# Will this change to a Trainium2 kernel pass its check?

The kernel runs 3 model parts in a row (pe, gru, lumina) on the 8 cores of one Trainium2 chip. It is written with Tile and Bass and kept as a source tree under src/, which a build step joins into one file. The check builds it, runs it in the instruction-level simulator with the race detector on, and compares the outputs with a reference. The source before the change passes.

## The change

~~~diff
--- a/src/pe/attention.py
+++ b/src/pe/attention.py
@@ -6,7 +6,8 @@
 BLOCKS = (512, 768, 1024, 0, 256)
 Q, PER = 256, 5
 CHUNKS = ((0, 512), (512, 512), (1024, 256))
-SPREAD = (1, 1, 1, 1, 2)
+SPREAD = ((1, 0), (1, 0), (1, 1), (1, 1), (0, 0))
+AB = ("A", "B")
 def head(h):
     return slice(64 * h, 64 * h + 64)
 def tile(b, i):
@@ -18,14 +19,13 @@
     u = use(p)
     s.mx.wait(nc.tensor, u - 1)
     if p == 0:
-        s.ro.wait(nc.tensor, 5)
         s.ht.wait(nc.tensor, 10)
         s.qb.wait(nc.tensor, 6)
         s.vv.wait(nc.tensor, 5)
-    s.ro.wait(nc.tensor, 6 if b else 5)
+    s.ro.wait(nc.tensor, 12 if b else 10)
     q = slice(128 * tile(b, i), 128 * tile(b, i) + 128)
-    for h in range(2):
-        last = nc.tensor.matmul(a.bank((u + h) % 3, w), lhsT=t["QT"][head(h), q], rhs=t["KT"][head(h), at : at + w], start=True, stop=True)
+    for h, x in enumerate(AB):
+        last = nc.tensor.matmul(a.bank((u + h) % 3, w), lhsT=t["Q" + x][head(h), q], rhs=t["K" + x][head(h), at : at + w], start=True, stop=True)
     s.s.up(last)
 def max_pair(nc, a, t, s, p):
     s.s.wait(nc.vector, p + 1)
@@ -34,36 +34,36 @@
         s.mx.up(attend.maxima(nc, a.bank((use(p) + h) % 3, CHUNKS[p % 3][1]), t["mx"][:, i % 2, h, p % 3 : p % 3 + 1]))
 def negate(nc, t, s, i):
     s.mx.wait(nc.vector, use(3 * i + 2) + 2)
-    out = t["nmx"][:, tile(i // 2, i % 2), :].rearrange("p (x d) -> p x d", x=2)[:, :, 0]
-    s.nm.up(attend.negate(nc, t["mx"][:, i % 2, :, :], out))
+    s.nm.up(attend.negate(nc, t["mx"][:, i % 2, :, :], t["nmx"][:, tile(i // 2, i % 2), :]))
 def turn_maxima(nc, a, t, k, s, b):
     u = use(6 * b + 5) + 2
     s.mx.wait(nc.tensor, u - 2)
     s.nm.wait(nc.tensor, 2 * b + 2)
-    ps = a.bank_bf(u % 3, 256, rows=slice(0, 65))
     for i in range(2):
-        last = nc.tensor.transpose(ps[:, 128 * i : 128 * i + 128], t["nmx"][:, tile(b, i), 0:65], k.ident)
+        for h in range(2):
+            row = slice(64 - 64 * h, 65 - 64 * h)
+            last = nc.tensor.transpose(a.bank_bf(u % 3, 128, rows=row, at=128 * i), t["nmx"][:, tile(b, i), h : h + 1], k.ident)
     s.nt.up(last)
 def store_maxima(nc, a, t, s, b):
     u = use(6 * b + 5) + 2
     s.nt.wait(nc.vector, b + 1)
-    s.mx.up(nc.vector.tensor_copy(t["nmT"][0:65, BLOCKS[b] : BLOCKS[b] + Q], a.bank_bf(u % 3, 256, rows=slice(0, 65))))
+    s.fr.wait(nc.vector, 6)
+    for h, x in enumerate(AB):
+        row = slice(64 - 64 * h, 65 - 64 * h)
+        last = nc.vector.tensor_copy(t["Q" + x][row, BLOCKS[b] : BLOCKS[b] + Q], a.bank_bf(u % 3, 256, rows=row))
+    s.mx.up(last)
 def scores(nc, a, t, s, n):
     b, pair = n // PER, 4 + 2 * (n % 2)
     s.mx.wait(nc.tensor, use(6 * b + 5) + 3)
     s.ex.wait(nc.tensor, n - 1)
     if n == 0:
         s.t1.wait(nc.tensor, 6)
+        s.fr.wait(nc.tensor, 6)
     q = slice(BLOCKS[b], BLOCKS[b] + Q)
     for kt in range(2):
         j = 2 * (n % PER) + kt
-        keys = slice(128 * j, 128 * j + 128)
-        for h in range(2):
-            nc.tensor.matmul(a.bank(pair + h, Q, at=Q * kt), lhsT=t["KT"][head(h), keys], rhs=t["QT"][head(h), q], start=kt == 0, stop=False, skip_group_check=True)
-    for h in range(2):
-        r = slice(64 * h, 64 * h + 1)
-        both = t["nmT"][r, q].unsqueeze(1).broadcast_to([1, 2, Q])
-        last = nc.tensor.matmul(a.bank(pair + h).rearrange("p (n q) -> p n q", n=2), lhsT=t["ones"][r, :], rhs=both, start=False, stop=True, skip_group_check=True)
+        for h, x in enumerate(AB):
+            last = nc.tensor.matmul(a.bank(pair + h, Q, at=Q * kt), lhsT=t["K" + x][:, 128 * j : 128 * j + 128], rhs=t["Q" + x][:, q], start=True, stop=True)
     s.st2.up(last)
 def exponentials(nc, a, t, s, n):
     s.st2.wait(nc.scalar, n + 1)
@@ -103,19 +103,21 @@
         s.nd.up(attend.weigh(nc, out, cut(ps), cut(rc)))
 def programs(nc, a, t, k, s):
     n_blocks = len(BLOCKS)
-    for p in range(6):
-        score_pair(nc, a, t, s, p)
+    pairs = iter(range(6 * n_blocks))
+    for _ in range(6):
+        score_pair(nc, a, t, s, next(pairs))
         warm(nc, a, t, 3)
     turn_maxima(nc, a, t, k, s, 0)
     scores(nc, a, t, s, 0)
     for n in range(PER * n_blocks):
-        b, p = n // PER, 6 * (n // PER + 1) + sum(SPREAD[: n % PER])
-        if n + 1 < PER * n_blocks and (n + 1) % PER:
+        b, (before, behind) = n // PER, SPREAD[n % PER]
+        if (n + 1) % PER:
             scores(nc, a, t, s, n + 1)
-        if b + 1 < n_blocks:
-            for x in range(SPREAD[n % PER]):
-                score_pair(nc, a, t, s, p + x)
+        if b + 1 < n_blocks and before:
+            score_pair(nc, a, t, s, next(pairs))
         weigh(nc, a, t, s, n)
+        if b + 1 < n_blocks and behind:
+            score_pair(nc, a, t, s, next(pairs))
         if n % PER == PER - 1 and b + 1 < n_blocks:
             turn_maxima(nc, a, t, k, s, b + 1)
             scores(nc, a, t, s, n + 1)
@@ -128,10 +130,9 @@
             max_pair(nc, a, t, s, p)
             if p % 6 == 3:
                 negate(nc, t, s, 2 * b)
-            if p % 6 == 0 and b > 1:
-                divide(nc, a, t, s, b - 2)
         negate(nc, t, s, 2 * b + 1)
         store_maxima(nc, a, t, s, b)
-    divide(nc, a, t, s, n_blocks - 2)
+        if b:
+            divide(nc, a, t, s, b - 1)
     divide(nc, a, t, s, n_blocks - 1)
 
--- a/src/pe/front.py
+++ b/src/pe/front.py
@@ -13,7 +13,7 @@
         yield step[0], int(step[1:] or 0)
 def section(tc, a, t, k, ins, stream):
     nc = tc.nc
-    s = sems(tc, "pf", "vt vec bm be ws st ag ve rs hr tr ht cd ct cs pj qb rt t1 ro pv vv s mx nm nt st2 ex po ln rc nd pp wo fin")
+    s = sems(tc, "pf", "vt vec bm be ws st ag ve rs hr tr ht cd ct cs pj qb rt t1 qc ro fr pv vv s mx nm nt st2 ex po ln rc nd pp wo fin")
     done = {}
     a.used.clear()
     with tc.tile_critical(name="pe_front", done=done):
@@ -22,6 +22,7 @@
         tk |= load.second(nc, t, ins, stream, tk)
         for i in range(c.TILES):
             ln_a.rstd(nc, t, k, s, i)
+        qkv.frame(nc, t, s)
         for op, i in steps(PE):
             if op == "T":
                 ln_a.transpose(nc, a, t, k, s, i)
@@ -67,7 +68,7 @@
                 qkv.combine(nc, a, t, s, UNIT[op.upper()](i))
         attention.programs(nc, a, t, k, s)
         s.vv.wait(nc.sync, 5)
-        s.ro.wait(nc.sync, 6)
+        s.ro.wait(nc.sync, 12)
         tk["w_down"] = load.down(nc, t, ins, stream, 1)
         tk |= l_load.modulation(nc, t, ins, stream)
         proj.fold_scale(nc, t, s, stream, tk)
--- a/src/pe/plan.py
+++ b/src/pe/plan.py
@@ -25,15 +25,16 @@
     "tiny": ("D", 3840, (128, 4), F32),
     "cosT": ("D", 4096, (128, 1280), BF),
     "sinT": ("D", 6656, (128, 1280), BF),
-    "QT": ("D", 9216, (128, 1280), BF),
-    "KT": ("D", 11776, (128, 1280), BF),
+    "QA": ("D", 9216, (128, 1280), BF),
+    "QB": ("D", 11776, (128, 1280), BF),
+    "KA": ("D", 28160, (128, 1280), BF),
+    "KB": ("D", 61440, (128, 1280), BF),
     "V": ("D", 14336, (128, 10, 192), BF),
     "bvrow": ("D", 18176, (1, 128), BF),
     "bvraw": ("D", 18432, (1, 128), BF),
     "rope_tmp": ("D", 32768, (128, 2, 512), BF),
     "PT": ("D", 19456, (128, 3, 1024), BF),
-    "nmx": ("D", 25600, (128, 10, 128), BF),
-    "nmT": ("D", 28160, (128, 1280), BF),
+    "nmx": ("D", 25600, (128, 10, 2), BF),
     "rc": ("D", 30720, (128, 2, 256), F32),
     "send_g": ("D", 34816, (128, 8, 96), BF),
     "send_e": ("D", 36352, (128, 8, 64), BF),
--- a/src/pe/proj.py
+++ b/src/pe/proj.py
@@ -5,7 +5,8 @@
 def bc(t, own, j):
     return t["bc_" + own][0 : OWN[own], j, :]
 def fold_scale(nc, t, s, stream, tk):
-    s.ro.wait(nc.gpsimd, 6)
+    s.ro.wait(nc.gpsimd, 12)
+    s.fr.wait(nc.gpsimd, 6)
     stream.need(nc.gpsimd, tk["bc"][0])
     for ch in range(c.K):
         stream.need(nc.gpsimd, tk["w_o"][ch // 4])
--- a/src/pe/qkv.py
+++ b/src/pe/qkv.py
@@ -5,7 +5,13 @@
 ALU = mybir.AluOpType
 def unit(m):
     at, n = c.GROUPS[m // 2]
-    return (0 if m % 2 else 1), at, n, ("QT" if m % 2 else "KT")
+    return (0 if m % 2 else 1), at, n, ("QA", "QB") if m % 2 else ("KA", "KB")
+def frame(nc, t, s):
+    s.rs.wait(nc.gpsimd, c.TILES)
+    jobs = [(name, slice(half, half + 64), 0.0) for name, half in (("QA", 64), ("QB", 0), ("KA", 64), ("KB", 0))]
+    for name, rows, value in jobs + [("KA", slice(64, 65), 1.0), ("KB", slice(0, 1), 1.0)]:
+        s.fr.wait(nc.gpsimd, s.fr.n)
+        s.fr.up(nc.gpsimd.memset(t[name][rows, :], value))
 def duplicate(nc, t, s, stream, tk, j):
     for ticket in tk["cs"][3 * j : 3 * j + 3]:
         stream.need(nc.scalar, ticket)
@@ -45,16 +51,17 @@
     s.t1.wait(nc.tensor, m - 1)
     s.rt.up(nc.tensor.matmul(a.bank(4 + m % 2, n), lhsT=k.rot, rhs=t["qk0"][:, col, at : at + n], start=True, stop=True))
 def combine(nc, a, t, s, m):
-    col, at, n, out = unit(m)
+    col, at, n, names = unit(m)
     cols = slice(at, at + n)
-    tmp, dst = t["rope_tmp"][:, m % 2, 0:n], t[out][:, cols]
+    q, tmp = t["qk0"][:, col, cols], t["rope_tmp"][:, m % 2, 0:n]
     s.cs.wait(nc.vector, 6)
-    s.qb.wait(nc.vector, m + 1)
-    nc.vector.tensor_tensor(out=dst, in0=t["qk0"][:, col, cols], in1=t["cosT"][:, cols], op=ALU.mult)
     s.rt.wait(nc.vector, m + 1)
     s.t1.up(nc.vector.tensor_tensor(out=tmp, in0=a.bank(4 + m % 2, n), in1=t["sinT"][:, cols], op=ALU.mult))
-    s.t1.wait(nc.vector, m + 1)
-    s.ro.up(nc.vector.tensor_tensor(out=dst, in0=dst, in1=tmp, op=ALU.add))
+    s.qc.up(nc.vector.tensor_tensor(out=q, in0=q, in1=t["cosT"][:, cols], op=ALU.mult))
+    s.qc.wait(nc.vector, m + 1)
+    for h, name in enumerate(names):
+        rows = slice(64 * h, 64 * h + 64)
+        s.ro.up(nc.vector.tensor_tensor(out=t[name][rows, cols], in0=q[rows], in1=tmp[rows], op=ALU.add))
 def values(nc, a, t, s, v):
     s.ws.wait(nc.tensor, 8)
     s.ht.wait(nc.tensor, 2 * v + 2)
--- a/src/schedule.py
+++ b/src/schedule.py
@@ -25,8 +25,8 @@
     k = Consts(tc, a)
     t = a.place(PE_PLAN)
     a.place(LUMINA_EARLY)
-    for name, value in (("ones", 1.0), ("nmx", 0.0), ("V", 1.0)):
-        nc.vector.memset(t[name][:], value)
+    nc.vector.memset(t["ones"][:, :], 1.0)
+    nc.vector.memset(t["V"][:, :, 64:128], 1.0)
     k.early(nc)
     stream = Stream(tc)
     tk = front.section(tc, a, t, k, ins, stream)
~~~

## Review

The diff moves QB, KA and KB to offsets 11776, 28160 and 61440 of area D in src/pe/plan.py and drops nmT and the wide nmx. Which other tiles of the plan lie over those bytes, and how are areas laid out in this file?

~~~text
$ cat -n src/pe/plan.py | sed -n '1,80p'
1	from src.common.arena import BF, F32
2	PLAN = {
3	    "x": ("A", 0, (128, 10, 1024), BF),
4	    "hT": ("A", 20480, (128, 8, 1280), BF),
5	    "wraw": ("A", 40960, (128, 3, 8, 128), BF),
6	    "wqkv": ("A", 47104, (128, 3, 8, 128), BF),
7	    "hrow0": ("A", 53248, (128, 1024), BF),
8	    "hrow1": ("A", 55296, (128, 1024), BF),
9	    "hrow2": ("D", 30720, (128, 1024), BF),
10	    "qk0": ("A", 57344, (128, 2, 1280), BF),
11	    "csrow": ("A", 62464, (128, 2, 10, 32), BF),
12	    "w_down": ("A", 0, (128, 32, 1024), BF),
13	    "w_up": ("B", 0, (128, 8, 4096), BF),
14	    "w_o": ("C", 0, (128, 8, 1024), BF),
15	    "csdup": ("D", 19456, (128, 2, 10, 128), BF),
16	    "vec": ("D", 3136, (128, 48), F32),
17	    "gain": ("D", 3328, (128, 8), F32),
18	    "bqk": ("D", 3872, (128, 2), BF),
19	    "gb_a": ("D", 3424, (128, 2, 8), BF),
20	    "mv": ("D", 3456, (128, 16, 2), F32),
21	    "rs": ("D", 3584, (128, 16), F32),
22	    "beff": ("D", 3648, (128, 4), F32),
23	    "raw": ("D", 3680, (128, 2, 12), F32),
24	    "mx": ("D", 3776, (128, 2, 2, 3), F32),
25	    "tiny": ("D", 3840, (128, 4), F32),
26	    "cosT": ("D", 4096, (128, 1280), BF),
27	    "sinT": ("D", 6656, (128, 1280), BF),
28	    "QT": ("D", 9216, (128, 1280), BF),
29	    "KT": ("D", 11776, (128, 1280), BF),
30	    "V": ("D", 14336, (128, 10, 192), BF),
31	    "bvrow": ("D", 18176, (1, 128), BF),
32	    "bvraw": ("D", 18432, (1, 128), BF),
33	    "rope_tmp": ("D", 32768, (128, 2, 512), BF),
34	    "PT": ("D", 19456, (128, 3, 1024), BF),
35	    "nmx": ("D", 25600, (128, 10, 128), BF),
36	    "nmT": ("D", 28160, (128, 1280), BF),
37	    "rc": ("D", 30720, (128, 2, 256), F32),
38	    "send_g": ("D", 34816, (128, 8, 96), BF),
39	    "send_e": ("D", 36352, (128, 8, 64), BF),
40	    "recv_g": ("D", 37376, (128, 8, 96), BF),
41	    "recv_e": ("D", 38912, (128, 8, 64), BF),
42	    "xo_g": ("D", 39936, (96, 1024), BF),
43	    "xo_e": ("D", 41984, (128, 512), BF),
44	    "bc_g": ("D", 43008, (128, 4, 1024), BF),
45	    "bc_e": ("D", 51200, (128, 4, 512), BF),
46	    "xb_g": ("D", 55296, (96, 1024), F32),
47	    "xb_e": ("D", 59392, (128, 512), F32),
48	    "h2T": ("D", 61440, (128, 8, 160), BF),
49	    "ones": ("D", 64000, (128, 128), BF),
50	    "vrow": ("D", 64256, (48, 128), BF),
51	    "hid": ("D", 4096, (128, 32, 160), BF),
52	    "bb_g": ("D", 19456, (96, 1024), F32),
53	    "bb_e": ("D", 23552, (128, 512), F32),
54	    "h2_g": ("D", 25600, (96, 1024), BF),
55	    "h2_e": ("D", 27648, (128, 512), BF),
56	    "y_g": ("D", 28672, (96, 1024), BF),
57	    "y_e": ("D", 30720, (128, 512), BF),
58	}
~~~

In plan.py KA takes D 28160 to 30720, once nmT, ahead of hrow2; KB takes D 61440 to 64000, exactly h2T. Open: leftover names QT, KT, nmT; the semaphores rs, fr, qc, ro; LUMINA_EARLY over D; unset V and nmx columns. Where does src/ name these?

~~~text
$ grep -rnE '"(QT|KT|nmT|nmx|h2T|rope_tmp|hrow2|ones|qk0)"|s\.(rs|fr|qc|ro)\b|LUMINA_EARLY' src
src/pe/proj.py:8:    s.ro.wait(nc.gpsimd, 6)
src/pe/mlp.py:21:        last = pe.matmul(ps, lhsT=t["w_up"][:, ch, 128 * m : 128 * m + 128], rhs=t["h2T"][:, ch, :], start=ch == 0, stop=ch == c.K - 1)
src/pe/front.py:70:        s.ro.wait(nc.sync, 6)
src/pe/plan.py:9:    "hrow2": ("D", 30720, (128, 1024), BF),
src/pe/plan.py:10:    "qk0": ("A", 57344, (128, 2, 1280), BF),
src/pe/plan.py:28:    "QT": ("D", 9216, (128, 1280), BF),
src/pe/plan.py:29:    "KT": ("D", 11776, (128, 1280), BF),
src/pe/plan.py:33:    "rope_tmp": ("D", 32768, (128, 2, 512), BF),
src/pe/plan.py:35:    "nmx": ("D", 25600, (128, 10, 128), BF),
src/pe/plan.py:36:    "nmT": ("D", 28160, (128, 1280), BF),
src/pe/plan.py:48:    "h2T": ("D", 61440, (128, 8, 160), BF),
src/pe/plan.py:49:    "ones": ("D", 64000, (128, 128), BF),
src/pe/ln_m.py:43:    s.rs.up(norm.rstd(nc, mv(t, own)[:, 1:2], rs(t, own), k.mhalf[0 : OWN[own], 0:1], c.EPS, s.ve, 1.0 if own == "g" else -1.0))
src/pe/ln_m.py:45:    s.rs.wait(nc.vector, 1 if own == "g" else 2)
src/pe/ln_m.py:75:            scale(nc, t, s, eng, ch, t["h2T"][:, ch, 0:96], a.bank_bf(4 + ch // 5, 96, at=128 * (ch % 5)))
src/pe/ln_m.py:80:                scale(nc, t, s, eng, 4 * f + j, t["h2T"][:, 4 * f + j, 96:160], a.bank_bf(3 - j // 2, 64, at=128 * (j % 2) + 64 * f))
src/pe/ln_a.py:20:    s.bm.up(pe.matmul(row, lhsT=t["ones"][0:1, 0:1], rhs=t["bvraw"][:, :], start=False, stop=True))
src/pe/ln_a.py:48:    s.rs.up(norm.rstd(nc, t["mv"][:, i, 1:2], t["rs"][:, i : i + 1], k.mhalf[:, 0:1], c.EPS, s.ve))
src/pe/ln_a.py:50:    s.rs.wait(nc.vector, i + 1)
src/pe/attention.py:21:        s.ro.wait(nc.tensor, 5)
src/pe/attention.py:25:    s.ro.wait(nc.tensor, 6 if b else 5)
src/pe/attention.py:28:        last = nc.tensor.matmul(a.bank((u + h) % 3, w), lhsT=t["QT"][head(h), q], rhs=t["KT"][head(h), at : at + w], start=True, stop=True)
src/pe/attention.py:37:    out = t["nmx"][:, tile(i // 2, i % 2), :].rearrange("p (x d) -> p x d", x=2)[:, :, 0]
src/pe/attention.py:45:        last = nc.tensor.transpose(ps[:, 128 * i : 128 * i + 128], t["nmx"][:, tile(b, i), 0:65], k.ident)
src/pe/attention.py:50:    s.mx.up(nc.vector.tensor_copy(t["nmT"][0:65, BLOCKS[b] : BLOCKS[b] + Q], a.bank_bf(u % 3, 256, rows=slice(0, 65))))
src/pe/attention.py:62:            nc.tensor.matmul(a.bank(pair + h, Q, at=Q * kt), lhsT=t["KT"][head(h), keys], rhs=t["QT"][head(h), q], start=kt == 0, stop=False, skip_group_check=True)
src/pe/attention.py:65:        both = t["nmT"][r, q].unsqueeze(1).broadcast_to([1, 2, Q])
src/pe/attention.py:66:        last = nc.tensor.matmul(a.bank(pair + h).rearrange("p (n q) -> p n q", n=2), lhsT=t["ones"][r, :], rhs=both, start=False, stop=True, skip_group_check=True)
src/pe/qkv.py:8:    return (0 if m % 2 else 1), at, n, ("QT" if m % 2 else "KT")
src/pe/qkv.py:40:    s.qb.up(nc.scalar.activation(t["qk0"][:, col, at : at + n], a.bank(2 + m % 2, n), AF.Identity, bias=t["beff"][:, col : col + 1]))
src/pe/qkv.py:46:    s.rt.up(nc.tensor.matmul(a.bank(4 + m % 2, n), lhsT=k.rot, rhs=t["qk0"][:, col, at : at + n], start=True, stop=True))
src/pe/qkv.py:50:    tmp, dst = t["rope_tmp"][:, m % 2, 0:n], t[out][:, cols]
src/pe/qkv.py:53:    nc.vector.tensor_tensor(out=dst, in0=t["qk0"][:, col, cols], in1=t["cosT"][:, cols], op=ALU.mult)
src/pe/qkv.py:57:    s.ro.up(nc.vector.tensor_tensor(out=dst, in0=dst, in1=tmp, op=ALU.add))
src/pe/qkv.py:67:        last = nc.tensor.matmul(ps, lhsT=t["ones"][0:1, :], rhs=t["bvrow"][:, :], start=False, stop=True)
src/gru/recur.py:14:        nc.tensor.matmul(rz, lhsT=t["ones"][0:1, 0:32], rhs=b_rz, start=True, stop=False)
src/gru/recur.py:15:        nc.tensor.matmul(nx, lhsT=t["ones"][0:1, 0:32], rhs=b_n, start=True, stop=False)
src/schedule.py:16:from src.lumina.plan import EARLY as LUMINA_EARLY
src/schedule.py:27:    a.place(LUMINA_EARLY)
src/schedule.py:28:    for name, value in (("ones", 1.0), ("nmx", 0.0), ("V", 1.0)):
(43 lines in all)
~~~

The 40 printed lines of 43 name QT, KT, nmT and nmx in plan.py, attention.py, qkv.py and schedule.py:28 alone, h2T among others in ln_m.py:75 and 80, and rs incremented at ln_a.py:48. Pair and divide order changed too: what do weigh, exponentials, divide and programs wait for in attention.py?

~~~text
$ cat -n src/pe/attention.py | sed -n '56,135p'
56	        s.t1.wait(nc.tensor, 6)
57	    q = slice(BLOCKS[b], BLOCKS[b] + Q)
58	    for kt in range(2):
59	        j = 2 * (n % PER) + kt
60	        keys = slice(128 * j, 128 * j + 128)
61	        for h in range(2):
62	            nc.tensor.matmul(a.bank(pair + h, Q, at=Q * kt), lhsT=t["KT"][head(h), keys], rhs=t["QT"][head(h), q], start=kt == 0, stop=False, skip_group_check=True)
63	    for h in range(2):
64	        r = slice(64 * h, 64 * h + 1)
65	        both = t["nmT"][r, q].unsqueeze(1).broadcast_to([1, 2, Q])
66	        last = nc.tensor.matmul(a.bank(pair + h).rearrange("p (n q) -> p n q", n=2), lhsT=t["ones"][r, :], rhs=both, start=False, stop=True, skip_group_check=True)
67	    s.st2.up(last)
68	def exponentials(nc, a, t, s, n):
69	    s.st2.wait(nc.scalar, n + 1)
70	    s.po.wait(nc.scalar, n - 2)
71	    s.ex.up(nc.scalar.activation(t["PT"][:, n % 3, :], a.bank(4 + 2 * (n % 2), 1024), AF.Exp, scale=c.SCALE))
72	def weigh(nc, a, t, s, n):
73	    b = n // PER
74	    s.ex.wait(nc.tensor, n + 1)
75	    if n % PER == 0:
76	        s.nd.wait(nc.tensor, 2 * b)
77	    for kt in range(2):
78	        j = 2 * (n % PER) + kt
79	        for h in range(2):
80	            last = nc.tensor.matmul(a.bank(3, Q, at=Q * h), lhsT=t["V"][:, j, 64 * h : 64 * h + 128], rhs=t["PT"][:, n % 3, 512 * h + Q * kt : 512 * h + Q * kt + Q],
81	                                    start=j == 0 and h == 0, stop=j == c.TILES - 1, skip_group_check=True)
82	    s.po.up(last)
83	def invert(nc, a, t, s, b):
84	    s.po.wait(nc.scalar, PER * b + PER)
85	    s.nd.wait(nc.scalar, 2 * b - 2)
86	    rc = t["rc"][:, b % 2, :]
87	    for h in range(2):
88	        s.ln.up(attend.log_sums(nc, a.bank(3, Q, rows=head(1 - h), at=Q * h), rc[head(h)]))
89	    s.ln.wait(nc.scalar, 2 * b + 2)
90	    s.rc.up(attend.inverse(nc, rc))
91	def divide(nc, a, t, s, b):
92	    s.rc.wait(nc.vector, b + 1)
93	    at = BLOCKS[b]
94	    for h in range(2):
95	        ps, rc = a.bank(3, Q, rows=head(h), at=Q * h), t["rc"][head(h), b % 2, :]
96	        if at < c.FIRST:
97	            out = t["send_e"][head(h), at // 64 : at // 64 + 4, :]
98	            cut = lambda x: x.rearrange("p (r i) -> p r i", r=4)
99	        else:
100	            step = (at - c.FIRST) // 128
101	            out = t["send_g"][head(h), :, :].rearrange("p r (t i) -> p t r i", t=6)[:, step : step + 2, :, :]
102	            cut = lambda x: x.rearrange("p (t r i) -> p t r i", t=2, r=8)
103	        s.nd.up(attend.weigh(nc, out, cut(ps), cut(rc)))
104	def programs(nc, a, t, k, s):
105	    n_blocks = len(BLOCKS)
106	    for p in range(6):
107	        score_pair(nc, a, t, s, p)
108	        warm(nc, a, t, 3)
109	    turn_maxima(nc, a, t, k, s, 0)
110	    scores(nc, a, t, s, 0)
111	    for n in range(PER * n_blocks):
112	        b, p = n // PER, 6 * (n // PER + 1) + sum(SPREAD[: n % PER])
113	        if n + 1 < PER * n_blocks and (n + 1) % PER:
114	            scores(nc, a, t, s, n + 1)
115	        if b + 1 < n_blocks:
116	            for x in range(SPREAD[n % PER]):
117	                score_pair(nc, a, t, s, p + x)
118	        weigh(nc, a, t, s, n)
119	        if n % PER == PER - 1 and b + 1 < n_blocks:
120	            turn_maxima(nc, a, t, k, s, b + 1)
121	            scores(nc, a, t, s, n + 1)
122	    for n in range(PER * n_blocks):
123	        exponentials(nc, a, t, s, n)
124	        if n % PER == PER - 1:
125	            invert(nc, a, t, s, n // PER)
126	    for b in range(n_blocks):
127	        for p in range(6 * b, 6 * b + 6):
128	            max_pair(nc, a, t, s, p)
129	            if p % 6 == 3:
130	                negate(nc, t, s, 2 * b)
131	            if p % 6 == 0 and b > 1:
132	                divide(nc, a, t, s, b - 2)
133	        negate(nc, t, s, 2 * b + 1)
134	        store_maxima(nc, a, t, s, b)
135	    divide(nc, a, t, s, n_blocks - 2)
~~~

The diff puts divide(b-1) behind store_maxima(b), where the printed lines have divide(b-2) after a block's first max_pair; weigh's nd.wait(2b) stands behind turn_maxima(b), so no wait looks circular so far. The diff calls qkv.frame in src/pe/front.py after ln_a.rstd. What is emitted before and after it there?

~~~text
$ cat -n src/pe/front.py | sed -n '1,80p'
1	from src.common.sems import sems
2	from src.common.warm import warm
3	from src.lumina import load as l_load
4	from src.pe import attention, ln_a, load, proj, qkv
5	from src.pe import config as c
6	PE = """H12 T0 H3 T1 H2 B K0 T2 Q0 T3 V0 c0 c1 T4 c2 V1 c3 T5 c4 c5 K1 k0 T6 Q1 q0 T7 V2 k1 T8 q1 V3 T9 K2 Q2
7	        k2 V4 q2"""
8	ACT = "W T0 T1 B K0 D0 T2 Q0 D1 T3 V0 c0 c1 T4 c2 V1 c3 T5 c4 c5 K1 T6 Q1 T7 V2 T8 V3 T9 K2 Q2 V4"
9	DVE = "S0 G0 S1 N0 G1 A W S2 N1 G2 S3 N2 G3 S4 N3 G4 S5 N4 G5 S6 N5 G6 S7 N6 G7 S8 N7 G8 S9 N8 G9 k0 q0 N9 k1 q1 k2 q2"
10	UNIT = {"K": lambda g: 2 * g, "Q": lambda g: 2 * g + 1}
11	def steps(order):
12	    for step in order.split():
13	        yield step[0], int(step[1:] or 0)
14	def section(tc, a, t, k, ins, stream):
15	    nc = tc.nc
16	    s = sems(tc, "pf", "vt vec bm be ws st ag ve rs hr tr ht cd ct cs pj qb rt t1 ro pv vv s mx nm nt st2 ex po ln rc nd pp wo fin")
17	    done = {}
18	    a.used.clear()
19	    with tc.tile_critical(name="pe_front", done=done):
20	        tk = load.first(nc, t, ins, stream)
21	        nc.scalar.preload_act_table_set("natural_log_exp_and_others")
22	        tk |= load.second(nc, t, ins, stream, tk)
23	        for i in range(c.TILES):
24	            ln_a.rstd(nc, t, k, s, i)
25	        for op, i in steps(PE):
26	            if op == "T":
27	                ln_a.transpose(nc, a, t, k, s, i)
28	            elif op == "B":
29	                ln_a.biases(nc, a, t, s, stream, tk)
30	            elif op == "H":
31	                warm(nc, a, t, i, 6)
32	            elif op == "c":
33	                qkv.table_block(nc, a, t, k, s, i)
34	            elif op == "V":
35	                qkv.values(nc, a, t, s, i)
36	            elif op in "KQ":
37	                qkv.project(nc, a, t, s, UNIT[op](i))
38	            else:
39	                qkv.rotate(nc, a, t, k, s, UNIT[op.upper()](i))
40	        for op, i in steps(ACT):
41	            if op == "D":
42	                qkv.duplicate(nc, t, s, stream, tk, i)
43	            elif op == "W":
44	                ln_a.scale_weights(nc, t, s, stream, tk, nc.scalar, range(3))
45	            elif op == "T":
46	                ln_a.evacuate(nc, a, t, s, i)
47	            elif op == "B":
48	                ln_a.store_biases(nc, a, t, s, stream, tk)
49	            elif op == "c":
50	                qkv.store_block(nc, a, t, s, i)
51	            elif op == "V":
52	                qkv.store_values(nc, a, t, s, i)
53	            else:
54	                qkv.add_bias(nc, a, t, s, UNIT[op](i))
55	        for op, i in steps(DVE):
56	            if op == "S":
57	                ln_a.stats(nc, t, s, stream, tk, i)
58	            elif op == "G":
59	                ln_a.aggregate(nc, t, s, i)
60	            elif op == "N":
61	                ln_a.normalize(nc, t, s, i)
62	            elif op == "A":
63	                ln_a.gain(nc, t, s, stream, tk)
64	            elif op == "W":
65	                ln_a.scale_weights(nc, t, s, stream, tk, nc.vector, range(3, 8))
66	            else:
67	                qkv.combine(nc, a, t, s, UNIT[op.upper()](i))
68	        attention.programs(nc, a, t, k, s)
69	        s.vv.wait(nc.sync, 5)
70	        s.ro.wait(nc.sync, 6)
71	        tk["w_down"] = load.down(nc, t, ins, stream, 1)
72	        tk |= l_load.modulation(nc, t, ins, stream)
73	        proj.fold_scale(nc, t, s, stream, tk)
74	        for eng in (nc.vector, nc.scalar, nc.tensor, nc.gpsimd):
75	            s.fin.up(eng.drain(fusable=True))
76	        done[(s.fin.sem, 4)] = a.touched()
77	    return tk
~~~

front.py lines 23-24 emit the ten ln_a.rstd steps before qkv.frame, and src/pe/ln_a.py:48 increments rs with norm.rstd's return. On which engine is rs raised, and what else in ln_a.py uses gpsimd or D bytes, or could meet frame's memsets?

~~~text
$ cat -n src/pe/ln_a.py | sed -n '1,80p'
1	from concourse import mybir
2	from src.common import norm
3	from src.pe import config as c
4	AF = mybir.ActivationFunctionType
5	ALU = mybir.AluOpType
6	def gain(nc, t, s, stream, tk):
7	    stream.need(nc.vector, tk["gb"][0])
8	    s.vec.up(nc.vector.tensor_copy(t["gain"][:, :], t["gb_a"][:, 0, :]))
9	def biases(nc, a, t, s, stream, tk):
10	    pe = nc.tensor
11	    for ticket in [tk["gb"][1]] + tk["w"] + [tk["bv"]]:
12	        stream.need(pe, ticket)
13	    b_a = t["gb_a"][:, 1, :]
14	    for m in range(2):
15	        for ch in range(c.K):
16	            pe.matmul(a.bank(7, 1, at=m), lhsT=t["wraw"][:, m, ch, :], rhs=b_a[:, ch : ch + 1], start=ch == 0, stop=ch == c.K - 1)
17	    row = a.bank(7, 128, rows=slice(0, 1), at=64)
18	    for ch in range(c.K):
19	        pe.matmul(row, lhsT=b_a[:, ch : ch + 1], rhs=t["wraw"][:, 2, ch, :], start=ch == 0, stop=False)
20	    s.bm.up(pe.matmul(row, lhsT=t["ones"][0:1, 0:1], rhs=t["bvraw"][:, :], start=False, stop=True))
21	def store_biases(nc, a, t, s, stream, tk):
22	    for ticket in tk["bqk"]:
23	        stream.need(nc.scalar, ticket)
24	    s.bm.wait(nc.scalar, 1)
25	    for m in range(2):
26	        s.be.up(nc.scalar.activation(t["beff"][:, m : m + 1], a.bank(7, 1, at=m), AF.Identity, bias=t["bqk"][:, m : m + 1]))
27	    s.be.up(nc.scalar.copy(t["bvrow"][:, :], a.bank(7, 128, rows=slice(0, 1), at=64)))
28	def scale_weights(nc, t, s, stream, tk, eng, chunks):
29	    s.vec.wait(eng, 1)
30	    for ticket in tk["w"]:
31	        stream.need(eng, ticket)
32	    for ch in chunks:
33	        out, w, g = t["wqkv"][:, :, ch, :], t["wraw"][:, :, ch, :], t["gain"][:, ch : ch + 1]
34	        if eng is nc.scalar:
35	            s.ws.up(eng.activation(out, w, AF.Copy, scale=g))
36	        else:
37	            s.ws.up(eng.tensor_scalar(out, w, g, None, ALU.mult))
38	def stats(nc, t, s, stream, tk, i):
39	    stream.need(nc.vector, tk["x", i])
40	    raw = t["raw"][:, i % 2, :]
41	    for j in range(2):
42	        s.st.up(nc.vector.bn_stats(out=raw[:, 6 * j : 6 * j + 6], in_=t["x"][:, i, 512 * j : 512 * j + 512]))
43	def aggregate(nc, t, s, i):
44	    s.st.wait(nc.vector, 2 * i + 2)
45	    s.ag.up(nc.vector.bn_aggr(out=t["mv"][:, i, :], in_=t["raw"][:, i % 2, :]))
46	def rstd(nc, t, k, s, i):
47	    s.ag.wait(nc.gpsimd, i + 1)
48	    s.rs.up(norm.rstd(nc, t["mv"][:, i, 1:2], t["rs"][:, i : i + 1], k.mhalf[:, 0:1], c.EPS, s.ve))
49	def normalize(nc, t, s, i):
50	    s.rs.wait(nc.vector, i + 1)
51	    s.tr.wait(nc.vector, i - 2)
52	    s.hr.up(norm.normalize(nc, t[f"hrow{i % 3}"][:, :], t["x"][:, i, :], t["mv"][:, i, 0:1], t["rs"][:, i : i + 1]))
53	def transpose(nc, a, t, k, s, i):
54	    s.hr.wait(nc.tensor, i + 1)
55	    s.ht.wait(nc.tensor, i - 1)
56	    ps, h = a.bank_bf(i % 2), t[f"hrow{i % 3}"]
57	    for ch in range(c.K):
58	        last = nc.tensor.transpose(ps[:, 128 * ch : 128 * ch + 128], h[:, ch :: c.K], k.ident)
59	    s.tr.up(last)
60	def evacuate(nc, a, t, s, i):
61	    s.tr.wait(nc.scalar, i + 1)
62	    ps = a.bank_bf(i % 2).rearrange("p (c r) -> p c r", c=c.K)
63	    s.ht.up(nc.scalar.copy(t["hT"][:, :, 128 * i : 128 * i + 128], ps))
~~~

ln_a.py:46-48 show gpsimd waiting for ag and rs raised by norm.rstd; hrow2, the third row tile of line 52, ends clear of KA. Open: combine waits for qc but no longer for t1 before reading tmp. What does src/common's rstd show of engines and counts?

~~~text
$ grep -rnE 'nc\.(vector|gpsimd|scalar)\.|^def (rstd|normalize|sems|maxima|negate|weigh)|^class|\.wait\(|\.up\(|def (up|wait|bank|bank_bf|place|early)|self\.n\b|65536|D"|transpose' src/common
src/common/norm.py:4:    return nc.vector.scalar_tensor_tensor(mv[:, 1:2], mv[:, 0:1], mv[:, 0:1], mv[:, 1:2], ALU.mult, ALU.add)
src/common/norm.py:8:    return nc.vector.scalar_tensor_tensor(mv[:, 1:2], mv[:, 0:1], mv[:, 0:1], mv[:, 1:2], ALU.mult, ALU.subtract)
src/common/norm.py:9:def rstd(nc, var, out, mhalf, eps, sem, sign=1.0):
src/common/norm.py:11:        first = nc.gpsimd.tensor_scalar(out, var, eps, None, ALU.add)
src/common/norm.py:13:        first = nc.gpsimd.tensor_scalar(out, var, sign, eps, ALU.mult, ALU.add)
src/common/norm.py:14:    sem.wait(nc.gpsimd, sem.up(first))
src/common/norm.py:15:    return nc.gpsimd.tensor_tensor(out=out, in0=out, in1=mhalf, op=ALU.pow)
src/common/norm.py:16:def normalize(nc, out, x, mean, r):
src/common/norm.py:17:    return nc.vector.tensor_scalar(out, x, mean, r, ALU.subtract, ALU.mult)
src/common/arena.py:5:REGIONS = {"A": (0, 65536), "B": (65536, 65536), "C": (131072, 16384), "D": (147456, 65344)}
src/common/arena.py:8:class Tensors(dict):
src/common/arena.py:15:class Arena:
src/common/arena.py:24:    def place(self, plan):
src/common/arena.py:34:    def bank(self, i, cols=BANK, rows=slice(0, 128), at=0):
src/common/arena.py:39:    def bank_bf(self, i, cols=2 * BANK, rows=slice(0, 128), at=0):
src/common/stream.py:2:class Stream:
src/common/consts.py:8:    "cst": ("D", 0, (128, 5, 128), BF),
src/common/consts.py:9:    "ident32": ("D", 1280, (128, 128), F32),
src/common/consts.py:10:    "gmix": ("D", 1792, (128, 2, 128), F32),
src/common/consts.py:11:    "mhalf": ("D", 2816, (128, 16), F32),
src/common/consts.py:12:    "eps": ("D", 2880, (128, 8), F32),
src/common/consts.py:14:class Consts:
src/common/consts.py:20:        nc.gpsimd.memset(i32[:, :], 0.0)
src/common/consts.py:21:        nc.gpsimd.affine_select(out=i32[:, :], in_=i32[:, :], compare_op=ALU.not_equal, fill=1.0, base=0, pattern=[[-1, 128]], channel_multiplier=1)
src/common/consts.py:22:        nc.vector.tensor_copy(self.ident, i32[:, :])
src/common/consts.py:23:        nc.vector.memset(t["mhalf"][:, :], -0.5)
src/common/consts.py:24:        nc.vector.memset(t["eps"][:, :], 1e-6)
src/common/consts.py:31:    def early(self, nc):
src/common/consts.py:33:        nc.vector.tensor_copy(self.rot[:, 1::2], i32[:, 0::2])
src/common/consts.py:34:        nc.vector.tensor_scalar(self.rot[:, 0::2], i32[:, 1::2], -1.0, None, ALU.mult)
src/common/consts.py:38:            nc.gpsimd.memset(self.head_mean[64 * i : 64 * i + 64, 64 - 64 * i : 128 - 64 * i], 0.0)
src/common/consts.py:39:            nc.gpsimd.memset(self.head_mean[64 * i : 64 * i + 64, 64 * i : 64 * i + 64], 1.0 / 64)
src/common/consts.py:40:        nc.vector.memset(self.pick0[:, 0:32], 0.0)
src/common/consts.py:41:        nc.vector.memset(self.pick1[:, 0:32], 0.0)
src/common/consts.py:44:            nc.vector.tensor_reduce(out=self.pick0[:, 0:16], in_=by16, axis=AX.X, op=ALU.add)
src/common/consts.py:45:            nc.vector.tensor_reduce(out=self.pick1[:, 16:32], in_=by16, axis=AX.X, op=ALU.add)
src/common/consts.py:48:            nc.vector.tensor_reduce(out=mix[:, 0:w], in_=i32[:, :].rearrange("p (j m) -> p m j", j=n), axis=AX.X, op=ALU.add)
src/common/consts.py:49:            nc.vector.tensor_scalar(mix[:, 0:w], mix[:, 0:w], 1.0 / n, None, ALU.mult)
src/common/consts.py:51:                nc.vector.tensor_copy(mix[:, w * j : w * j + w], mix[:, 0:w])
src/common/rope.py:12:    return nc.scalar.copy(dst, csrow[:, j, :, :].unsqueeze(3).broadcast_to([128, n, 32, 2]))
(56 lines in all)
~~~

norm.py:11-15 put rstd on gpsimd, so rs and frame share that engine, and the first instruction's result is awaited there before the second instruction reads it. Open: does a wait for qc also order the earlier tmp write, and store_maxima's first copy, whose only signal is the second's?

~~~text
$ grep -rnE 'in[ -]order|program order|race detector|same engine|same-engine|has_written|pending.zero|zero.region|start=True|pipelin' docs
(library or docs, not printed)
~~~

The grep pointed to docs/trainium-docs/engines/02-vector-engine.md, lines 325-354, on successive vector instructions that no wait separates and on the partition quadrants of their inputs. When does a signal cover earlier instructions, and can combine's half-row adds or store_maxima's one-row copies hang?

~~~text
$ cat -n docs/trainium-docs/engines/02-vector-engine.md | sed -n '313,366p'
(library or docs, not printed)
~~~

Lines 331-350 of that page give a model: a vector instruction with an input that starts in another quadrant than the first input last read from the same memory, where that is known, is held until all vector work before it is done, which fits store_maxima's rows 64 and 0; the two inputs of each of combine's adds share a start quadrant, so neither add begins a hanging pair. Open: turn_maxima's one-row outputs at partition 64. What restricts transpose and matmul outputs?

~~~text
$ grep -rnE 'def (transpose|matmul)\(|tile_position|base_partition\(\) (==|in|%|not)|is_transpose|skip_group_check|has_written|zero_region|pending_zero' lib/concourse/bass.py
(nothing)
~~~

That path gave no line, so the output restriction at partition 64 is still open. Open too: KA and KB against tiles of other plans, LUMINA_EARLY first (src/schedule.py:16 and 27), and who fills V's columns outside 64 to 127. What lies in D from 15000 up, and who names V?

~~~text
$ grep -rnE '\("D", (1[5-9]|2[0-9]|30|5[0-9]|6[0-9])[0-9]{3},|EARLY|t\["V"\]|GROUPS =|def use|return 2 \* p|front\.section' src
src/pe/config.py:9:GROUPS = ((0, 256), (256, 512), (768, 512))
src/pe/plan.py:9:    "hrow2": ("D", 30720, (128, 1024), BF),
src/pe/plan.py:15:    "csdup": ("D", 19456, (128, 2, 10, 128), BF),
src/pe/plan.py:31:    "bvrow": ("D", 18176, (1, 128), BF),
src/pe/plan.py:32:    "bvraw": ("D", 18432, (1, 128), BF),
src/pe/plan.py:34:    "PT": ("D", 19456, (128, 3, 1024), BF),
src/pe/plan.py:35:    "nmx": ("D", 25600, (128, 10, 128), BF),
src/pe/plan.py:36:    "nmT": ("D", 28160, (128, 1280), BF),
src/pe/plan.py:37:    "rc": ("D", 30720, (128, 2, 256), F32),
src/pe/plan.py:45:    "bc_e": ("D", 51200, (128, 4, 512), BF),
src/pe/plan.py:46:    "xb_g": ("D", 55296, (96, 1024), F32),
src/pe/plan.py:47:    "xb_e": ("D", 59392, (128, 512), F32),
src/pe/plan.py:48:    "h2T": ("D", 61440, (128, 8, 160), BF),
src/pe/plan.py:49:    "ones": ("D", 64000, (128, 128), BF),
src/pe/plan.py:50:    "vrow": ("D", 64256, (48, 128), BF),
src/pe/plan.py:52:    "bb_g": ("D", 19456, (96, 1024), F32),
src/pe/plan.py:53:    "bb_e": ("D", 23552, (128, 512), F32),
src/pe/plan.py:54:    "h2_g": ("D", 25600, (96, 1024), BF),
src/pe/plan.py:55:    "h2_e": ("D", 27648, (128, 512), BF),
src/pe/plan.py:56:    "y_g": ("D", 28672, (96, 1024), BF),
src/pe/plan.py:57:    "y_e": ("D", 30720, (128, 512), BF),
src/pe/attention.py:14:def use(p):
src/pe/attention.py:15:    return 2 * p + p // 6
src/pe/attention.py:80:            last = nc.tensor.matmul(a.bank(3, Q, at=Q * h), lhsT=t["V"][:, j, 64 * h : 64 * h + 128], rhs=t["PT"][:, n % 3, 512 * h + Q * kt : 512 * h + Q * kt + Q],
src/pe/qkv.py:71:    out = t["V"][:, 2 * v : 2 * v + 2, :].rearrange("p n (x d) -> p n x d", x=3)[:, :, 0::2, :]
src/gru/plan.py:14:    "gom": ("D", 15744, (96, 256), F32),
src/gru/plan.py:15:    "gb_in": ("D", 16768, (1, 2304), BF),
src/gru/plan.py:16:    "gb_o": ("D", 21376, (64, 768), BF),
src/gru/plan.py:17:    "gb_ol": ("D", 22912, (128, 384), BF),
src/gru/plan.py:18:    "gxl": ("D", 23680, (128, 384), BF),
src/gru/plan.py:19:    "gyl": ("D", 24448, (128, 384), BF),
src/gru/plan.py:20:    "gyp": ("D", 25216, (64, 768), BF),
src/gru/plan.py:21:    "gtr": ("D", 26752, (128, 6, 96), BF),
src/schedule.py:16:from src.lumina.plan import EARLY as LUMINA_EARLY
src/schedule.py:27:    a.place(LUMINA_EARLY)
src/schedule.py:32:    tk = front.section(tc, a, t, k, ins, stream)
src/lumina/plan.py:2:EARLY = {
src/lumina/plan.py:5:    "bmod": ("D", 64512, (65, 384), BF),
src/lumina/plan.py:6:    "lvrow": ("D", 18688, (12, 128), BF),
src/lumina/plan.py:7:    "condb": ("D", 18944, (128, 12), BF),
(58 lines in all)
~~~

KA and KB meet no tile of gru/plan.py or lumina/plan.py in the printed list, and qkv.py:71 fills V's outer columns while memset keeps 64 to 127. GROUPS put block 512 inside unit 3, under ro 10. Open: frame's s.fr.n and warm's operands. What do src/common's lines show?

~~~text
$ grep -rnE '\.n\b|t\["[QKVno][A-Za-z]*"\]|def (up|wait|warm|bank|bank_bf|touched|negate)|wait_ge|then_inc|matmul|at :|2 \* at|if .*<= ?0|if .*> ?0|self\.used|self\.sem' src/common
src/common/norm.py:6:    return nc.tensor.matmul(ps, lhsT=mix, rhs=mv, start=True, stop=True)
src/common/warm.py:1:def warm(nc, a, t, n, bank=7, times=4):
src/common/warm.py:2:    ones = t["ones"][:, :].unsqueeze(1).broadcast_to([128, times, 128])
src/common/warm.py:4:        last = nc.tensor.matmul(a.bank(bank, 128 * times).rearrange("p (n c) -> p n c", n=times), lhsT=t["ones"][:, :], rhs=ones, start=True, stop=True)
src/common/arena.py:11:        self.used = used
src/common/arena.py:13:        self.used.add(name)
src/common/arena.py:22:        self.used = set()
src/common/arena.py:23:        self.t = Tensors(self.used)
src/common/arena.py:34:    def bank(self, i, cols=BANK, rows=slice(0, 128), at=0):
src/common/arena.py:37:        self.used.add(i // 2)
src/common/arena.py:39:    def bank_bf(self, i, cols=2 * BANK, rows=slice(0, 128), at=0):
src/common/arena.py:47:    def touched(self, *but):
src/common/arena.py:48:        names = [n for n in self.used if n not in but]
src/common/stream.py:14:            queue.wait_ge(sem, 16 * turn)
src/common/stream.py:15:        queue.dma_start(out=out, in_=in_).then_inc(sem, 16)
src/common/stream.py:22:            engine.wait_ge(sem, value)
src/common/rope.py:6:        src = source[at : at + 128 * w, :].rearrange("(p n) d -> p n d", n=w)
src/common/rope.py:14:    return nc.tensor.matmul(ps[:, n :: w] if w > 1 else ps, lhsT=dup[:, j, tile, :], rhs=ident, start=True, stop=True, skip_group_check=True)
src/common/sems.py:3:        self.sem = tc.alloc_semaphore(name)
src/common/sems.py:4:        self.n = 0
src/common/sems.py:6:    def up(self, inst, by=1):
src/common/sems.py:7:        inst.then_inc(self.sem, by)
src/common/sems.py:8:        self.n += by
src/common/sems.py:9:        return self.n
src/common/sems.py:10:    def wait(self, engine, value):
src/common/sems.py:13:            engine.wait_ge(self.sem, value)
src/common/attend.py:7:def negate(nc, partial, out):
~~~

sems.py:3-13 start n at 0, up adds one, wait takes that value, so frame's six memsets chain from 1 to 6; warm.py names ones alone, a kept tile. Open: the tile position of turn_maxima's transposes onto partition 64. What do the libraries say of it?

~~~text
$ grep -rnE 'def transpose\(|tile_position( is None| =|\[|\()|col(umn)?_(pos|tile|grp)[a-z_]* = |(out|dst|psum)[a-z_.]*(base_partition|start_partition)[a-z_()]* (%|in|not in|==)|infer_tile' lib/concourse
(library or docs, not printed)
~~~

The last grep showed four transpose stubs and no rule for output partitions, so that restriction stays open and is weighed as open. The memory, counts and wait order that were read show no fault. What does the check say of the changed kernel?

## Verdict

1. The change splits queries and keys per head into QA, QB, KA, KB, pads the other half with zeros, and carries the negated maximum in row 64 or 0 against a key row of ones.
2. Memory: KA (28160-30720) ends where hrow2 begins; KB (61440-64000) covers h2T, written in ln_m.py:75-80, likely after the drains of front.py:74-76. The gru and lumina lines printed do not meet them; that list was cut at 40 lines.
3. Frame: rs is raised on gpsimd (norm.py:15, ln_a.py:48) from ag, with no dependence on frame. Six memsets chain through sems.py:6-13; store_maxima and scores wait for fr 6.
4. combine: rt now precedes the in-place write of qk0, read by rotate's matmul. The wait for qc follows a later vector instruction than tmp's; the old t1 wait covered its earlier unsignalled product in the same way, so completion order likely holds. Add inputs share quadrants: no hang.
5. Counts: ro doubles to 10 and 12; block 512 lies in unit 3.
6. Order: divide(b-1) needs weigh of block b-1, ahead of turn_maxima(b); weigh's nd 2b then resolves. Pairs total 30.
7. Repeated start=True in a bank occurs in ln_a.py:14-16; lines 57-58 put several transposes into one bank.
8. V: qkv.py:71 fills the outer columns.
9. Heaviest risk, open: one-row transposes onto partition 64; no restriction was found. Likely accepted.

Forecast: passes.

## The check

~~~text
tile_stack_pe_gru_lumina.py: 40 modules, 1524 lines
Relative error of output 0 in the simulator: 3.135e-03
Relative error of output 1 in the simulator: 4.352e-03
Relative error of output 2 in the simulator: 4.836e-03
1 passed
~~~

## What the pass rests on

The check passed, with relative errors up to 4.836e-03, so the one-row transposes onto partition 64 were accepted. The diff's combine now orders the tmp and qk0 writes before both adds by one qc wait. How do combine and rotate stand in the changed src/pe/qkv.py?

~~~text
$ cat -n src/pe/qkv.py | sed -n '8,66p'
8	    return (0 if m % 2 else 1), at, n, ("QA", "QB") if m % 2 else ("KA", "KB")
9	def frame(nc, t, s):
10	    s.rs.wait(nc.gpsimd, c.TILES)
11	    jobs = [(name, slice(half, half + 64), 0.0) for name, half in (("QA", 64), ("QB", 0), ("KA", 64), ("KB", 0))]
12	    for name, rows, value in jobs + [("KA", slice(64, 65), 1.0), ("KB", slice(0, 1), 1.0)]:
13	        s.fr.wait(nc.gpsimd, s.fr.n)
14	        s.fr.up(nc.gpsimd.memset(t[name][rows, :], value))
15	def duplicate(nc, t, s, stream, tk, j):
16	    for ticket in tk["cs"][3 * j : 3 * j + 3]:
17	        stream.need(nc.scalar, ticket)
18	    for h in range(2):
19	        s.cd.up(rope.duplicate(nc, t["csrow"], t["csdup"], c.TILES, j, h))
20	def block(x):
21	    return x // 3, *((0, 4, 0), (512, 4, 4), (1024, 2, 8))[x % 3]
22	def table_block(nc, a, t, k, s, x):
23	    j, at, w, tile = block(x)
24	    s.cd.wait(nc.tensor, 2 * j + 2)
25	    s.cs.wait(nc.tensor, x - 1)
26	    for n in range(w):
27	        last = rope.transpose(nc, t["csdup"], j, tile + n, w, n, k.ident, a.bank(4 + x % 2, 128 * w))
28	    s.ct.up(last)
29	def store_block(nc, a, t, s, x):
30	    j, at, w, _ = block(x)
31	    s.ct.wait(nc.scalar, x + 1)
32	    s.cs.up(nc.scalar.copy(t[("cosT", "sinT")[j]][:, at : at + 128 * w], a.bank(4 + x % 2, 128 * w)))
33	def project(nc, a, t, s, m):
34	    col, at, n, _ = unit(m)
35	    s.ws.wait(nc.tensor, 8)
36	    s.ht.wait(nc.tensor, (at + n) // 128)
37	    s.qb.wait(nc.tensor, m - 1)
38	    ps = a.bank(2 + m % 2, n)
39	    for ch in range(c.K):
40	        last = nc.tensor.matmul(ps, lhsT=t["wqkv"][:, col, ch, :], rhs=t["hT"][:, ch, at : at + n], start=ch == 0, stop=ch == c.K - 1)
41	    s.pj.up(last)
42	def add_bias(nc, a, t, s, m):
43	    col, at, n, _ = unit(m)
44	    s.be.wait(nc.scalar, 2)
45	    s.pj.wait(nc.scalar, m + 1)
46	    s.qb.up(nc.scalar.activation(t["qk0"][:, col, at : at + n], a.bank(2 + m % 2, n), AF.Identity, bias=t["beff"][:, col : col + 1]))
47	def rotate(nc, a, t, k, s, m):
48	    col, at, n, _ = unit(m)
49	    s.qb.wait(nc.tensor, m + 1)
50	    s.cs.wait(nc.tensor, 6)
51	    s.t1.wait(nc.tensor, m - 1)
52	    s.rt.up(nc.tensor.matmul(a.bank(4 + m % 2, n), lhsT=k.rot, rhs=t["qk0"][:, col, at : at + n], start=True, stop=True))
53	def combine(nc, a, t, s, m):
54	    col, at, n, names = unit(m)
55	    cols = slice(at, at + n)
56	    q, tmp = t["qk0"][:, col, cols], t["rope_tmp"][:, m % 2, 0:n]
57	    s.cs.wait(nc.vector, 6)
58	    s.rt.wait(nc.vector, m + 1)
59	    s.t1.up(nc.vector.tensor_tensor(out=tmp, in0=a.bank(4 + m % 2, n), in1=t["sinT"][:, cols], op=ALU.mult))
60	    s.qc.up(nc.vector.tensor_tensor(out=q, in0=q, in1=t["cosT"][:, cols], op=ALU.mult))
61	    s.qc.wait(nc.vector, m + 1)
62	    for h, name in enumerate(names):
63	        rows = slice(64 * h, 64 * h + 64)
64	        s.ro.up(nc.vector.tensor_tensor(out=t[name][rows, cols], in0=q[rows], in1=tmp[rows], op=ALU.add))
65	def values(nc, a, t, s, v):
66	    s.ws.wait(nc.tensor, 8)
~~~

Lines 59-64 of qkv.py show the adds reading both q and tmp, written just before on vector, with line 61's wait for qc as the fence between them. Does the check still pass when that wait asks for one count fewer?

In src/pe/qkv.py, line 61 makes vector wait for qc m + 1 before lines 62-64 add the rotated product in rope_tmp to the in-place product in qk0. With the wait one count lower, it no longer counts the unit's own product, and the first add likely reads qk0 before line 60 is known to have finished: the race detector should name a RaceCondition on that tile.

~~~diff
--- a/src/pe/qkv.py
+++ b/src/pe/qkv.py
@@ -58,7 +58,7 @@
     s.rt.wait(nc.vector, m + 1)
     s.t1.up(nc.vector.tensor_tensor(out=tmp, in0=a.bank(4 + m % 2, n), in1=t["sinT"][:, cols], op=ALU.mult))
     s.qc.up(nc.vector.tensor_tensor(out=q, in0=q, in1=t["cosT"][:, cols], op=ALU.mult))
-    s.qc.wait(nc.vector, m + 1)
+    s.qc.wait(nc.vector, m)
     for h, name in enumerate(names):
         rows = slice(64 * h, 64 * h + 64)
         s.ro.up(nc.vector.tensor_tensor(out=t[name][rows, cols], in0=q[rows], in1=tmp[rows], op=ALU.add))
~~~

Data race: the race detector likely reports a RaceCondition between the vector write of qk0 at qkv.py line 60 and the read by the add at line 64, both on the vector engine.

~~~text
tile_stack_pe_gru_lumina.py: 40 modules, 1524 lines
E   concourse.bass_interp.WorkerRaceCondition: Worker process crashed during simulation: 1 (exit code 1), 2 (exit code 1), 3 (exit code 1), 4 (exit code 1), 5 (exit code 1), 6 (exit code 1), 7 (exit code 1), 8 (exit code 1)
E   Worker 1 raised bass_rust.RaceCondition: Single-core race (core 0)
E   READ(timed_kernel/qk0_115) without proper synchronization with prior op WRITE(timed_kernel/qk0_115) which is DVE instruction #54, but this READ is only synchronized with DVE instructions through #50.
E   Prior Instruction I-805 : DVE TensorTensor out=[dt.bfloat16@timed_kernel/qk0_115_set+1280:[[2560, 128], [1, 256]]] in=[dt.bfloat16@timed_kernel/qk0_115_set+1280:[[2560, 128], [1, 256]], dt.bfloat16@timed_kernel/cosT_131_set:[[1280, 128], [1, 256]]] op=AluOpType.mult  update:S[pf_qc]++1 layer=timed_kernel
E   Current Instruction I-806 : DVE TensorTensor out=[dt.bfloat16@timed_kernel/KA_135_set:[[1280, 64], [1, 256]]] in=[dt.bfloat16@timed_kernel/qk0_115_set+1280:[[2560, 64], [1, 256]], dt.bfloat16@timed_kernel/rope_tmp_140_set:[[1024, 64], [1, 256]]] op=AluOpType.add  update:S[pf_ro]++1 layer=timed_kernel
E   Prior WRITE AP: PhysicalAccessPattern(ap=[[2560, 128], [1, 256]], offset=1280, dtype=dt.bfloat16, dynamic_ap_info=None, memref='timed_kernel/qk0_115', memsetref='timed_kernel/qk0_115_set', shape_register=None, bass_ap=None)
E   Current READ AP: PhysicalAccessPattern(ap=[[2560, 64], [1, 256]], offset=1280, dtype=dt.bfloat16, dynamic_ap_info=None, memref='timed_kernel/qk0_115', memsetref='timed_kernel/qk0_115_set', shape_register=None, bass_ap=None)
E   Shadow view of prior WRITE:207
E   Shadow view of current READ:377
E   Prior Instruction Traceback:
E     File "test_sim_stack_pe_gru_lumina.py", line 1161, in test_tile_stack_pe_gru_lumina
E       _rtest()
E     File "test_sim_stack_pe_gru_lumina.py", line 867, in test_tile_stack_pe_gru_lumina
E       _ret = tile_stack_pe_gru_lumina_kernel(tc, ins, outs)
E     File "src/main.py:8, in tile_stack_pe_gru_lumina_kernel
E       schedule__run(tc, ins, outs)
E     File "src/schedule.py:32, in schedule__run
E       tk = pe_front__section(tc, a, t, k, ins, stream)
E     File "src/pe/front.py:68, in pe_front__section
E       pe_qkv__combine(nc, a, t, s, pe_front__UNIT[op.upper()](i))
E     File "src/pe/qkv.py:60, in pe_qkv__combine
E       s.qc.up(nc.vector.tensor_tensor(out=q, in0=q, in1=t["cosT"][:, cols], op=pe_qkv__ALU.mult))
E   Current Instruction Traceback:
E     File "test_sim_stack_pe_gru_lumina.py", line 1161, in test_tile_stack_pe_gru_lumina
E       _rtest()
E     File "test_sim_stack_pe_gru_lumina.py", line 867, in test_tile_stack_pe_gru_lumina
E       _ret = tile_stack_pe_gru_lumina_kernel(tc, ins, outs)
E     File "src/main.py:8, in tile_stack_pe_gru_lumina_kernel
E       schedule__run(tc, ins, outs)
E     File "src/schedule.py:32, in schedule__run
E       tk = pe_front__section(tc, a, t, k, ins, stream)
E     File "src/pe/front.py:68, in pe_front__section
E       pe_qkv__combine(nc, a, t, s, pe_front__UNIT[op.upper()](i))
E     File "src/pe/qkv.py:64, in pe_qkv__combine
E       s.ro.up(nc.vector.tensor_tensor(out=t[name][rows, cols], in0=q[rows], in1=tmp[rows], op=pe_qkv__ALU.add))
E   caused by RuntimeError: in instruction I-806: OpDebugInfo(OpDebugInfoData { op_name: None, tensorizer_id: None, filename: Some("tile_stack_pe_gru_lumina.py"), lineno: Some(1321), bass_funcname: Some("pe_qkv__combine"), kernel_name: Some("test_tile_stack_pe_gru_lumina:timed_kernel"), 
E   (The other workers' errors are in this exception's `raised`, and on stderr.)
1 failed
~~~

## Why

In src/pe/qkv.py, combine writes rope_tmp at line 59 and overwrites qk0 in place at line 60; vector then waits for qc at m + 1 before the two adds of line 64 read both. The changed kernel passed with that wait. With the count lowered to m, the race detector raised a RaceCondition: the add into KA read qk0, written by DVE instruction #54, while synchronized only through #50. The raced tile is qk0, so the order on rope_tmp is not isolated. Nor do the runs isolate the fr waits, the doubled ro counts, the places of KA and KB, or the moved divide. In both passing versions, combine's adding step followed a vector wait, counted to the current unit, on the semaphore of the last vector write before it; in the changed version, one count lower on qc failed.

Read before the verdict: src/pe/plan.py:1-80, src/pe/attention.py:56-135, src/pe/front.py:1-80, src/pe/ln_a.py:1-80, docs/trainium-docs/engines/02-vector-engine.md:313-366.
